# Will this change to a Trainium2 kernel pass its check?

The kernel runs 3 model parts in a row (whispe, codegen350, persimmon) on the 8 cores of one Trainium2 chip. It is written with Tile and Bass and kept as a source tree under src/, which a build step joins into one file. The check builds it, runs it in the instruction-level simulator with the race detector on, and compares the outputs with a reference. The source before the change passes.

## The change

~~~diff
--- a/src/codegen350/attend.py
+++ b/src/codegen350/attend.py
@@ -1,14 +1,14 @@
 from src.codegen350.config import TOKENS
 from src.common.attention import CHUNK, Attention
 from src.common.types import ALU
-BANKS = {"s": (2, 3), "st": (4, 5), "av": 6, "row": 7}
+BANKS = {"s": (2, 3), "st": (4, 5), "av": 6, "row": 6}
 def prepare(k):
     for x in "qkv":
         k.take(f"c.{x}")
     k.live["c.p"] = None
     k.live["c.att"] = Attention(k, "c", TOKENS, True, BANKS)
     k["c.att"].prepare()
-def maxima(k, c):
+def maxima(k, c, fill):
     a = k["c.att"]
     for name in ("c.p", "c.mix"):
         if k.live.get(name) is None:
@@ -17,8 +17,10 @@
     for i in (2 * c, 2 * c + 1):
         for h in range(2):
             a.scores(i, h)
+        fill()
     a.max_row(c)
-def run(k, c):
+    fill()
+def run(k, c, fill):
     a = k["c.att"]
     def emit(h, mixed, rec):
         out = k["c.mix"][64 * h : 64 * h + 64, CHUNK * c : CHUNK * (c + 1)]
@@ -26,5 +28,7 @@
     for pair in range(c + 1):
         for h in range(2):
             a.weights(c, h, pair)
+            fill()
     a.values(c, emit)
+    fill()
 
--- a/src/codegen350/ffn_up.py
+++ b/src/codegen350/ffn_up.py
@@ -1,15 +1,15 @@
 from src.codegen350.config import HIDDEN
-from src.common.ffn import up
+from src.common.ffn import Up
 from src.common.landing import hidden
 from src.common.params import tall_columns
 from src.common.types import ACT
 def load(k):
     tall_columns(k, "c.bup", k.ins["codegen350_b_up"], HIDDEN // 128)
-def run(k, rows, bank):
+def start(k, rows, bank):
     if "c.hid" not in k.live:
         k.take("c.hid")
     def emit(m, out, pre):
         k.nc.scalar.activation(out=out, in_=pre, func=ACT.Gelu_apprx_tanh, bias=k["c.bup"][:, m : m + 1])
     positions = k["c.hid"][:, :, 8 * rows.start : 8 * rows.stop]
-    return up(k, "c_up", hidden(k, "e.h0", 64)[:, :, :, rows], k["c.wup"], positions, bank, 4, emit, later=True)
+    return Up(k, "c_up", hidden(k, "e.h0", 64)[:, :, :, rows], k["c.wup"], positions, bank, 4, emit)
 
--- a/src/codegen350/norm_in.py
+++ b/src/codegen350/norm_in.py
@@ -1,13 +1,13 @@
 from src.codegen350.config import MINE
 from src.common.landing import hidden
-from src.common.norms import normalize
+from src.common.norms import RowNorm
 from src.common.params import columns
 from src.common.transpose import BLOCKS, turn_rows
 def load(k, group):
     columns(k, "c.ga", k.ins["codegen350_g_a"], BLOCKS, group)
     columns(k, "c.ba", k.ins["codegen350_b_a"], BLOCKS, group)
 def norm(k):
-    normalize(k, k.take("c.z"), k["w.total0"], MINE)
+    RowNorm(k, k["w.total0"], MINE).write(k.take("c.z"))
 def send(k, bank):
     own, to = k.take("c.hl"), hidden(k, "e.h0", 64)
     turn_rows(k, "c_turn", bank, own, k["c.z"], MINE, lambda half: k.exchange.gather_blocks(to, own[:], half))
--- a/src/codegen350/plan.py
+++ b/src/codegen350/plan.py
@@ -17,8 +17,8 @@
     Buffer("c.sin", (128, 512), BF16, "start", "c.qkv"),
 ]
 WORK = [
-    Buffer("c.angle", (128, 2, 4, 16), BF16, "start", "w.out"),
-    Buffer("c.wide", (128, 2, 4, 128), BF16, "w.out", "w.out"),
+    Buffer("c.angle", (128, 2, 4, 16), BF16, "start", "w.down"),
+    Buffer("c.wide", (128, 2, 4, 128), BF16, "w.down", "w.down"),
     Buffer("c.z", (64, 1024), BF16, "c.norm", "c.norm"),
     Buffer("c.hl", (128, 8, 64), BF16, "c.norm", "c.attend"),
     Buffer("c.raw", (128, 3, 512), BF16, "c.qkv", "c.qkv"),
--- a/src/codegen350/qkv.py
+++ b/src/codegen350/qkv.py
@@ -4,7 +4,8 @@
 from src.common.landing import hidden
 from src.common.types import PARTS, SLICE
 def project(k, bank):
-    nc, h, scratch, raw = k.nc, hidden(k, "e.h0", 64), k.take("c.turn"), k.take("c.raw")
+    nc, h, raw = k.nc, hidden(k, "e.h0", 64), k.take("c.raw")
+    k.take("c.turn")
     ps = [k.banks.f32(f"c_{x}", bank + i) for i, x in enumerate("qkv")]
     for kb in range(8):
         k.live["c.arrived"] = scale_block(k, h, kb, k["c.ga"], k["c.ba"])
@@ -17,8 +18,11 @@
             nc.vector.tensor_copy(out=own, in_=got)
         else:
             nc.scalar.copy(out=own, in_=got)
-        if x != "v":
-            turn(k, raw[:, i, :], (scratch[:, 2 * i, :], scratch[:, 2 * i + 1, :]), k[f"c.{x}"], bank - 2 + i)
+def turns(k, bank, between):
+    raw, scratch = k["c.raw"], k["c.turn"]
+    for i, x in enumerate("qk"):
+        turn(k, raw[:, i, :], (scratch[:, 2 * i, :], scratch[:, 2 * i + 1, :]), k[f"c.{x}"], bank + i)
+        between()
 def values(k, bank):
     nc, vt, v = k.nc, k.banks.bf16("c_vt", bank, [PARTS, TILES, PARTS]), k["c.v"]
     for j in range(TILES):
--- a/src/common/ffn.py
+++ b/src/common/ffn.py
@@ -4,32 +4,40 @@
     return k.nc.vector.tensor_scalar(
         out=at, in0=at, scalar1=gain[:, kb : kb + 1], scalar2=bias[:, kb : kb + 1], op0=ALU.mult, op1=ALU.add
     )
-def up(k, name, h, w, hid, bank, group, emit, before=None, later=False):
-    stores = []
-    blocks, rows = h.shape[2], h.shape[3]
-    n = 8 * rows
-    per = 512 // n
-    for first in range(0, hid.shape[1], group):
-        ps = k.banks.f32(name, bank + first // per, group // per)
-        at = [ps[:, i // per, n * (i % per) : n * (i % per + 1)] for i in range(group)]
-        for kb in range(blocks):
-            if before and first == 0:
-                before(kb)
-            for i, m in enumerate(range(first, first + group)):
-                k.nc.tensor.matmul(
-                    at[i], lhsT=w[:, kb, PARTS * m : PARTS * (m + 1)], rhs=h[:, :, kb, :],
-                    start=kb == 0 and i % per == 0, stop=kb == blocks - 1, skip_group_check=per > 1,
-                )
-        for i, m in enumerate(range(first, first + group)):
-            own = hid[:, m, :].rearrange("p (j s t) -> p s j t", s=8, t=SLICE)
-            stores.append((m, own, at[i].rearrange("p (s j t) -> p s j t", s=8, t=SLICE)))
-        if not later:
-            while stores:
-                emit(*stores.pop(0))
-    def store():
-        for one in stores:
-            emit(*one)
-    return store
+class Up:
+    def __init__(self, k, name, h, w, hid, bank, group, emit, before=None):
+        self.k, self.name, self.h, self.w, self.hid = k, name, h, w, hid
+        self.bank, self.group, self.emit, self.before = bank, group, emit, before
+        self.ready, self.products = [], self._products()
+    def _products(self):
+        k, h, n, group = self.k, self.h, 8 * self.h.shape[3], self.group
+        per = 512 // n
+        blocks = h.shape[2]
+        for first in range(0, self.hid.shape[1], group):
+            ps = k.banks.f32(self.name, self.bank + first // per, group // per)
+            at = [ps[:, i // per, n * (i % per) : n * (i % per + 1)] for i in range(group)]
+            for kb in range(blocks):
+                if self.before and first == 0:
+                    self.before(kb)
+                for i, m in enumerate(range(first, first + group)):
+                    k.nc.tensor.matmul(
+                        at[i], lhsT=self.w[:, kb, PARTS * m : PARTS * (m + 1)], rhs=h[:, :, kb, :],
+                        start=kb == 0 and i % per == 0, stop=kb == blocks - 1, skip_group_check=per > 1,
+                    )
+                    yield
+            self.ready += [(m, at[m - first]) for m in range(first, first + group)]
+    def step(self, count):
+        for _ in range(count):
+            next(self.products, None)
+    def store(self):
+        split = "p (s j t) -> p s j t"
+        while self.ready:
+            m, pre = self.ready.pop(0)
+            self.emit(m, self.hid[:, m, :].rearrange("p (j s t) -> p s j t", s=8, t=SLICE), pre.rearrange(split, s=8, t=SLICE))
+    def run(self):
+        for _ in self.products:
+            self.store()
+        self.store()
 def down_tile(k, name, bank, pairs, j, out):
     for n in range(out.shape[1] // 512):
         ps, at = k.banks.f32(name, bank + n), slice(512 * n, 512 * (n + 1))
--- a/src/common/norms.py
+++ b/src/common/norms.py
@@ -30,18 +30,19 @@
     k.nc.vector.tensor_scalar(
         out=z[rows, :], in0=x[rows, :], scalar1=mv[rows, i, 0:1], scalar2=rstd[rows, i : i + 1], op0=ALU.subtract, op1=ALU.mult
     )
-def normalize(k, z, ps, rows):
-    nc = k.nc
-    mv = moments(k, [ps[:].rearrange("p a b -> p (a b)")], rows)
-    rstd = inverse_deviation(k, mv, rows)
-    shift = k.small.tile([PARTS, 1], F32, name="ln_shift")
-    nc.vector.scalar_tensor_tensor(
-        out=shift[rows, :], in0=mv[rows, 0, 0:1], scalar=-1.0, in1=rstd[rows, :], op0=ALU.mult, op1=ALU.mult
-    )
-    nc.vector.tensor_scalar(
-        out=z[rows, :CHUNK], in0=ps[rows, 0, :], scalar1=mv[rows, 0, 0:1], scalar2=rstd[rows, :], op0=ALU.subtract, op1=ALU.mult
-    )
-    nc.scalar.activation(out=z[rows, CHUNK:], in_=ps[rows, 1, :], func=ACT.Identity, bias=shift[rows, :], scale=rstd[rows, :])
+class RowNorm:
+    def __init__(self, k, ps, rows):
+        self.k, self.ps, self.rows = k, ps, rows
+        self.mv = moments(k, [ps[:].rearrange("p a b -> p (a b)")], rows)
+        self.rstd = inverse_deviation(k, self.mv, rows)
+    def write(self, z):
+        k, ps, rows, mean, rstd = self.k, self.ps, self.rows, self.mv[self.rows, 0, 0:1], self.rstd[self.rows, :]
+        shift = k.small.tile([PARTS, 1], F32, name="ln_shift")
+        k.nc.vector.scalar_tensor_tensor(out=shift[rows, :], in0=mean, scalar=-1.0, in1=rstd, op0=ALU.mult, op1=ALU.mult)
+        k.nc.vector.tensor_scalar(
+            out=z[rows, :CHUNK], in0=ps[rows, 0, :], scalar1=mean, scalar2=rstd, op0=ALU.subtract, op1=ALU.mult
+        )
+        k.nc.scalar.activation(out=z[rows, CHUNK:], in_=ps[rows, 1, :], func=ACT.Identity, bias=shift[rows, :], scale=rstd)
 def gain_bias(k, out, turned, gain, bias, engine):
     if engine == "act":
         k.nc.scalar.activation(out=out, in_=turned, func=ACT.Identity, bias=bias, scale=gain)
--- a/src/persimmon/norm_in.py
+++ b/src/persimmon/norm_in.py
@@ -1,5 +1,5 @@
 from src.common.landing import hidden
-from src.common.norms import normalize
+from src.common.norms import RowNorm
 from src.common.transpose import BLOCKS, turn_rows
 from src.common.types import BF16, PARTS
 from src.persimmon.config import ROWS
@@ -8,7 +8,7 @@
         t = k.live[f"p.{x}m"] = k.small.tile([PARTS, 2, BLOCKS], BF16, name=f"p_{x}m", bufs=1)
         k.nc.sync.dma_start(out=t[:], in_=k.ins[f"persimmon_{x}_m"].rearrange("(h p k) -> p h k", h=2, k=BLOCKS))
 def norm(k):
-    normalize(k, k.take("p.z"), k[f"c.total{ROWS.start}"], ROWS)
+    RowNorm(k, k[f"c.total{ROWS.start}"], ROWS).write(k.take("p.z"))
 def send(k, bank):
     own, to = k.take("p.zl"), hidden(k, "e.h1", 32)
     turn_rows(k, "p_turn", bank, own, k["p.z"], ROWS, lambda half: k.exchange.gather_blocks(to, own[:], half))
--- a/src/schedule.py
+++ b/src/schedule.py
@@ -58,50 +58,59 @@
     k.consts.selectors()
     w_out.prepare(k)
     w_out.project(k, w.LEAD, 2)
-    warm(k, 7, 10)
-    w_out.norm(k, w.LEAD)
+    warm(k, 7, 12)
+    w_out.measure(k, w.LEAD)
     w_out.send(k, w.LEAD, 4, "e.h0", "w.hl0")
+    w_out.keep(k, w.LEAD)
     w_out.project(k, w.TRAIL, 0)
-    warm(k, 7, 10)
-    w_out.norm(k, w.TRAIL)
-    w_out.send(k, w.TRAIL, 4, "e.h1", "w.hl1")
+    warm(k, 7, 14)
+    w_out.measure(k, w.TRAIL)
+    w_up.start(k, w.LEAD, "e.h0", 4, 2).run()
+    w_out.send(k, w.TRAIL, 2, "e.h1", "w.hl1")
+    w_out.keep(k, w.TRAIL)
+    k.stream.run_behind(p_plan.DOWN_LOADS[:2], k["w.arrived0"])
+    w_down.run(k, LEAD, (2, 4, 6, 2), lambda j: j != 0 and w_down.send(k, 0 if j == 1 else j, j + 1))
     c_rotary.tables(k)
-    w_up.run(k, w.LEAD, "e.h0", 4, 2)
-    k.stream.run_behind(p_plan.DOWN_LOADS[:2], k["w.arrived0"])
-    w_down.run(k, LEAD, (0, 2, 4, 6), lambda j: j != 0 and w_down.send(k, 0 if j == 1 else j, j + 1))
-    w_up.run(k, w.TRAIL, "e.h1", 0, 4, later=True)()
+    trail = w_up.start(k, w.TRAIL, "e.h1", 0, 4)
+    trail.run()
     k.nc.scalar.preload_act_table_set(EXP_SET)
     k.take_rows("w.y", w.MINE)
     w_hand.total(k, w.LEAD, LEAD, 2)
     c_norm.norm(k)
     w_down.run(k, TRAIL, (4, 6), lambda j: None)
     c_norm.send(k, 0)
-    w_down.send(k, 4, 6)
     w_hand.store(k, w.LEAD)
     c_attend.prepare(k)
     k.take_rows("c.y", c.MINE.stop)
-    warm(k, 7, 16)
+    warm(k, 7, 24)
     c_qkv.project(k, 4)
-    store_lead = c_up.run(k, c.LEAD, 0)
-    c_qkv.values(k, 7)
-    c_attend.maxima(k, 1)
-    c_attend.run(k, 1)
-    store_lead()
-    c_down.run(k, C_LEAD, (4, 6))
+    w_down.send(k, 4, 6)
+    lead = c_up.start(k, c.LEAD, 0)
+    lead.step(4)
+    c_qkv.turns(k, 2, lambda: lead.step(10))
+    c_qkv.values(k, 4)
+    fill = lambda: warm(k, 7, 2)
+    c_attend.maxima(k, 1, lambda: lead.step(4))
+    lead.step(32)
+    c_attend.run(k, 1, fill)
+    warm(k, 7, 5)
+    lead.store()
+    c_down.run(k, C_LEAD, (4, 2))
     w_hand.total(k, w.TRAIL, TRAIL, 0)
     w_hand.store(k, w.TRAIL)
+    k.nc.scalar.preload_act_table_set(EXP_SET)
+    c_attend.maxima(k, 0, fill)
+    c_attend.run(k, 0, fill)
+    c_hand.total(k, c.LEAD, C_LEAD, 0)
+    p_norm.norm(k)
+    trail = c_up.start(k, c.TRAIL, 2)
+    trail.step(32)
+    p_norm.send(k, 4)
     w_hand.to_rank0(k, w.LEAD, LEAD)
     w_hand.to_rank0(k, w.TRAIL, TRAIL)
-    k.nc.scalar.preload_act_table_set(EXP_SET)
-    c_attend.maxima(k, 0)
-    c_attend.run(k, 0)
-    c_hand.total(k, c.LEAD, C_LEAD, 0)
-    p_norm.norm(k)
-    store_trail = c_up.run(k, c.TRAIL, 2)
-    p_norm.send(k, 4)
     c_hand.store(k, c.LEAD)
-    store_trail()
-    c_down.run(k, C_TRAIL, (4, 6))
+    trail.store()
+    c_down.run(k, C_TRAIL, (4, 2))
     p_up.prepare(k)
     p_up.run(k, (0,))
     k.stream.run_behind(p_plan.DOWN_LOADS[2:], k["p.arrived"])
--- a/src/whispe/ffn_up.py
+++ b/src/whispe/ffn_up.py
@@ -1,11 +1,11 @@
-from src.common.ffn import scale_block, up
+from src.common.ffn import Up, scale_block
 from src.common.landing import hidden
 from src.common.params import tall_columns
 from src.common.types import ACT
 from src.whispe.config import HIDDEN
 def load(k):
     tall_columns(k, "w.bup", k.ins["whispe_b_up"], HIDDEN // 128)
-def run(k, rows, landing, bank, group, later=False):
+def start(k, rows, landing, bank, group):
     if "w.hid" not in k.live:
         k.take("w.hid")
     h = hidden(k, landing, rows.stop - rows.start)
@@ -14,5 +14,5 @@
     def before(kb):
         k.live[f"w.arrived{rows.start}"] = scale_block(k, h, kb, k["w.gm"], k["w.bm"])
     positions = k["w.hid"][:, :, 8 * rows.start : 8 * rows.stop]
-    return up(k, "w_up", h, k["w.wup"], positions, bank, group, emit, before, later)
+    return Up(k, "w_up", h, k["w.wup"], positions, bank, group, emit, before)
 
--- a/src/whispe/out_proj.py
+++ b/src/whispe/out_proj.py
@@ -1,5 +1,5 @@
 from src.common.landing import hidden, mixed
-from src.common.norms import normalize
+from src.common.norms import RowNorm
 from src.common.params import add_row, columns, row
 from src.common.transpose import BLOCKS, turn_rows
 from src.common.types import ALU
@@ -21,12 +21,14 @@
         nc.tensor.matmul(out, lhsT=k.consts.ident[:, rows], rhs=k["w.xl"][:, cols], start=False, stop=False)
         for r in range(8):
             nc.tensor.matmul(out, lhsT=mixg[:, r, :], rhs=wo[:, r, cols], start=False, stop=r == 7)
-def norm(k, rows):
-    normalize(k, k["w.z"], k[f"w.sum{rows.start}"], rows)
+def measure(k, rows):
+    k.live[f"w.norm{rows.start}"] = RowNorm(k, k[f"w.sum{rows.start}"], rows)
 def send(k, rows, bank, landing, hl):
-    own, ps = k.take(hl), k[f"w.sum{rows.start}"][rows].rearrange("p a b -> p (a b)")
-    to = hidden(k, landing, rows.stop - rows.start)
+    k[f"w.norm{rows.start}"].write(k["w.z"])
+    own, to = k.take(hl), hidden(k, landing, rows.stop - rows.start)
     turn_rows(k, "w_turn2", bank, own, k["w.z"], rows, lambda half: k.exchange.gather_blocks(to, own[:], half))
+def keep(k, rows):
+    ps = k[f"w.sum{rows.start}"][rows].rearrange("p a b -> p (a b)")
     k.nc.scalar.copy(out=k["w.hi"][rows, :], in_=ps)
     k.nc.vector.tensor_tensor(out=k["w.lo"][rows, :], in0=ps, in1=k["w.hi"][rows, :], op=ALU.subtract)
 
~~~

## Review

The diff reorders emission in src/schedule.py and changes two buffer spans in src/codegen350/plan.py: c.angle from "start".."w.out" to "start".."w.down", c.wide from "w.out".."w.out" to "w.down".."w.down". In what order do the take calls, the PSUM bank numbers and the stage marks stand in src/schedule.py around the changed hunk?

~~~text
$ cat -n src/schedule.py | sed -n '40,119p'
40	    w_norm.load(k)
41	    for one in (w_qkv.load, w_out.load, w_hand.load, c_norm.load, c_hand.load, p_finish.load):
42	        one(k, group)
43	    k.stream.small(k.nc.scalar, group)
44	    k.nc.scalar.preload_act_table_set(EXP_SET)
45	    k.stream.run(w_plan.LOADS + c_plan.LOADS)
46	    for one in (w_up.load, c_up.load, p_up.load):
47	        one(k)
48	    w_attend.prepare(k)
49	    k.take_rows("w.xl", w.MINE)
50	    k.consts.late()
51	def run(k):
52	    w_norm.run(k, w_qkv.Projections(k).step)
53	    k.stream.run(p_plan.UP_LOADS)
54	    k.local_rows(k["w.xl"], k.ins["whispe_x"], w.TILES)
55	    c_rotary.load(k)
56	    p_norm.load(k)
57	    w_attend.run(k)
58	    k.consts.selectors()
59	    w_out.prepare(k)
60	    w_out.project(k, w.LEAD, 2)
61	    warm(k, 7, 10)
62	    w_out.norm(k, w.LEAD)
63	    w_out.send(k, w.LEAD, 4, "e.h0", "w.hl0")
64	    w_out.project(k, w.TRAIL, 0)
65	    warm(k, 7, 10)
66	    w_out.norm(k, w.TRAIL)
67	    w_out.send(k, w.TRAIL, 4, "e.h1", "w.hl1")
68	    c_rotary.tables(k)
69	    w_up.run(k, w.LEAD, "e.h0", 4, 2)
70	    k.stream.run_behind(p_plan.DOWN_LOADS[:2], k["w.arrived0"])
71	    w_down.run(k, LEAD, (0, 2, 4, 6), lambda j: j != 0 and w_down.send(k, 0 if j == 1 else j, j + 1))
72	    w_up.run(k, w.TRAIL, "e.h1", 0, 4, later=True)()
73	    k.nc.scalar.preload_act_table_set(EXP_SET)
74	    k.take_rows("w.y", w.MINE)
75	    w_hand.total(k, w.LEAD, LEAD, 2)
76	    c_norm.norm(k)
77	    w_down.run(k, TRAIL, (4, 6), lambda j: None)
78	    c_norm.send(k, 0)
79	    w_down.send(k, 4, 6)
80	    w_hand.store(k, w.LEAD)
81	    c_attend.prepare(k)
82	    k.take_rows("c.y", c.MINE.stop)
83	    warm(k, 7, 16)
84	    c_qkv.project(k, 4)
85	    store_lead = c_up.run(k, c.LEAD, 0)
86	    c_qkv.values(k, 7)
87	    c_attend.maxima(k, 1)
88	    c_attend.run(k, 1)
89	    store_lead()
90	    c_down.run(k, C_LEAD, (4, 6))
91	    w_hand.total(k, w.TRAIL, TRAIL, 0)
92	    w_hand.store(k, w.TRAIL)
93	    w_hand.to_rank0(k, w.LEAD, LEAD)
94	    w_hand.to_rank0(k, w.TRAIL, TRAIL)
95	    k.nc.scalar.preload_act_table_set(EXP_SET)
96	    c_attend.maxima(k, 0)
97	    c_attend.run(k, 0)
98	    c_hand.total(k, c.LEAD, C_LEAD, 0)
99	    p_norm.norm(k)
100	    store_trail = c_up.run(k, c.TRAIL, 2)
101	    p_norm.send(k, 4)
102	    c_hand.store(k, c.LEAD)
103	    store_trail()
104	    c_down.run(k, C_TRAIL, (4, 6))
105	    p_up.prepare(k)
106	    p_up.run(k, (0,))
107	    k.stream.run_behind(p_plan.DOWN_LOADS[2:], k["p.arrived"])
108	    c_hand.total(k, c.TRAIL, C_TRAIL, 6)
109	    c_hand.store(k, c.TRAIL)
110	    p_up.run(k, (1,))
111	    c_hand.to_rank0(k, c.LEAD, C_LEAD)
112	    c_hand.to_rank0(k, c.TRAIL, C_TRAIL)
113	    p_down.run(k)
114	    p_finish.run(k)
~~~

src/schedule.py lines 58 to 79 showed the old order: c_rotary.tables at 68, both w_up runs at 69 and 72, c_norm.norm at 76. The stage marks do not stand there. From the plan.py hunk: which buffers in src/codegen350/plan.py carry which first and last stage?

~~~text
$ cat -n src/codegen350/plan.py | sed -n '1,50p'
1	from src.common.arena import Buffer
2	from src.common.stream import Load, blocked, tall, whole
3	from src.common.types import AXES, BF16
4	SHARDS = {
5	    "codegen350_w_q": (None, AXES), "codegen350_w_k": (None, AXES), "codegen350_w_v": (None, AXES),
6	    "codegen350_w_o": (AXES, None), "codegen350_w_up": (None, AXES), "codegen350_b_up": (AXES,),
7	    "codegen350_w_down": (AXES, None),
8	}
9	WEIGHTS = [
10	    Buffer("c.wq", (128, 8, 128), BF16, "start", "c.qkv"),
11	    Buffer("c.wk", (128, 8, 128), BF16, "start", "c.qkv"),
12	    Buffer("c.wv", (128, 8, 128), BF16, "start", "c.qkv"),
13	    Buffer("c.wo", (128, 1024), BF16, "start", "c.late"),
14	    Buffer("c.wup", (128, 8, 512), BF16, "start", "c.late"),
15	    Buffer("c.wdn", (128, 4, 1024), BF16, "start", "c.late"),
16	    Buffer("c.cos", (128, 512), BF16, "start", "c.qkv"),
17	    Buffer("c.sin", (128, 512), BF16, "start", "c.qkv"),
18	]
19	WORK = [
20	    Buffer("c.angle", (128, 2, 4, 16), BF16, "start", "w.out"),
21	    Buffer("c.wide", (128, 2, 4, 128), BF16, "w.out", "w.out"),
22	    Buffer("c.z", (64, 1024), BF16, "c.norm", "c.norm"),
23	    Buffer("c.hl", (128, 8, 64), BF16, "c.norm", "c.attend"),
24	    Buffer("c.raw", (128, 3, 512), BF16, "c.qkv", "c.qkv"),
25	    Buffer("c.turn", (128, 4, 512), BF16, "c.qkv", "c.qkv"),
26	    Buffer("c.q", (128, 2, 512), BF16, "w.late", "c.late"),
27	    Buffer("c.k", (128, 2, 512), BF16, "w.late", "c.late"),
28	    Buffer("c.v", (128, 2, 4, 128), BF16, "w.late", "c.late"),
29	    Buffer("c.p", (128, 2, 2, 4, 256), BF16, "c.attend", "c.late"),
30	    Buffer("c.mix", (128, 512), BF16, "c.attend", "c.late"),
31	    Buffer("c.hid", (128, 4, 512), BF16, "c.up", "c.late"),
32	    Buffer("c.part", (128, 4, 1024), BF16, "c.down", "c.late"),
33	    Buffer("c.y", (128, 1024), BF16, "w.late", "p.finish"),
34	]
35	LOADS = [
36	    Load("c.wq", whole, blocked("codegen350_w_q")),
37	    Load("c.wk", whole, blocked("codegen350_w_k")),
38	    Load("c.wv", whole, blocked("codegen350_w_v")),
39	    Load("c.wup", whole, blocked("codegen350_w_up")),
40	    Load("c.wo", whole, lambda ins: ins["codegen350_w_o"][:, :]),
41	    Load("c.wdn", whole, tall("codegen350_w_down")),
42	]
~~~

Lines 20 to 33 show c.raw and c.turn ending at c.qkv and c.hid starting at c.up, while the changed schedule takes c.hid in c_up.start before c_qkv.turns uses raw and turn. Following Buffer and k.take: which stage list exists, which Buffers of w and p does src/ declare, and who defines take, take_rows and Arena?

~~~text
$ grep -rnE 'Buffer\("w\.|Buffer\("p\.|STAGES|def take|class (Arena|Buffer|Banks)|def place|"w\.late"\,$' src
src/main.py:26:        k = Kit(tc, tc.nc, ins, outs, Arena(sbuf, schedule.buffers(TABLES), schedule.STAGES), Banks(psum), small)
src/schedule.py:27:STAGES = (
src/common/kit.py:15:    def take(self, name):
src/common/kit.py:18:    def take_rows(self, name, used):
src/common/arena.py:6:class Buffer:
src/common/arena.py:35:class Arena:
src/common/arena.py:40:    def take(self, name):
src/common/banks.py:4:class Banks:
src/whispe/plan.py:10:    Buffer("w.wq", (128, 8, 128), BF16, "start", "w.qkv"),
src/whispe/plan.py:11:    Buffer("w.wk", (128, 8, 128), BF16, "start", "w.qkv"),
src/whispe/plan.py:12:    Buffer("w.wv", (128, 8, 128), BF16, "start", "w.values"),
src/whispe/plan.py:13:    Buffer("w.wo", (128, 8, 1024), BF16, "start", "w.out"),
src/whispe/plan.py:14:    Buffer("w.wup", (128, 8, 512), BF16, "start", "w.late"),
src/whispe/plan.py:15:    Buffer("w.wdn", (128, 4, 1024), BF16, "start", "w.late"),
src/whispe/plan.py:18:    Buffer("w.x", (128, 6, 1024), BF16, "start", "w.norm"),
src/whispe/plan.py:19:    Buffer("w.xl", (128, 1024), BF16, "start", "w.out"),
src/whispe/plan.py:20:    Buffer("w.junk", (128, 1024), BF16, "start", "w.norm"),
src/whispe/plan.py:21:    Buffer("w.h", (128, 8, 768), BF16, "w.norm", "w.values"),
src/whispe/plan.py:22:    Buffer("w.q", (128, 2, 768), BF16, "start", "w.attend"),
src/whispe/plan.py:23:    Buffer("w.k", (128, 2, 768), BF16, "start", "w.attend"),
src/whispe/plan.py:24:    Buffer("w.v", (128, 2, 6, 128), BF16, "start", "w.attend"),
src/whispe/plan.py:25:    Buffer("w.p", (128, 2, 2, 6, 256), BF16, "w.attend", "w.attend"),
src/whispe/plan.py:26:    Buffer("w.mix", (128, 768), BF16, "w.attend", "w.out"),
src/whispe/plan.py:27:    Buffer("w.hi", (128, 1024), BF16, "w.out", "w.last"),
src/whispe/plan.py:28:    Buffer("w.lo", (128, 1024), BF16, "w.out", "w.last"),
src/whispe/plan.py:29:    Buffer("w.z", (96, 1024), BF16, "w.out", "w.out"),
src/whispe/plan.py:30:    Buffer("w.hl0", (128, 8, 64), BF16, "w.out", "w.late"),
src/whispe/plan.py:31:    Buffer("w.hl1", (128, 8, 32), BF16, "w.out", "w.late"),
src/whispe/plan.py:32:    Buffer("w.hid", (128, 4, 768), BF16, "w.up", "w.late"),
src/whispe/plan.py:33:    Buffer("w.part", (128, 6, 1024), BF16, "w.down", "w.late"),
src/whispe/plan.py:34:    Buffer("w.y", (128, 1024), BF16, "w.hand", "c.late"),
src/persimmon/plan.py:10:    Buffer("p.z", (64, 1024), BF16, "p.norm", "p.norm"),
src/persimmon/plan.py:11:    Buffer("p.zl", (128, 8, 32), BF16, "p.norm", "p.up"),
src/persimmon/plan.py:12:    Buffer("p.h", (128, 16, 256), BF16, "p.up", "p.up"),
src/persimmon/plan.py:13:    Buffer("p.relu", (128, 2, 256), F32, "p.up", "p.up"),
src/persimmon/plan.py:14:    Buffer("p.hid", (128, 8, 256), BF16, "p.up", "p.down"),
src/persimmon/plan.py:15:    Buffer("p.part", (128, 2, 2048), BF16, "p.down", "p.finish"),
src/persimmon/plan.py:16:    Buffer("p.y", (64, 2048), BF16, "p.finish", "p.finish"),
src/build.py:181:    def place(name):
~~~

The grep listed the Buffers with literal names of w and p, with w.wup ending at w.late, and placed the Arena at src/common/arena.py line 35 and STAGES at src/schedule.py line 27. It did not print the stage order. How does Arena place a Buffer, and what does take do?

~~~text
$ cat -n src/common/arena.py | sed -n '1,75p'
1	from dataclasses import dataclass
2	from concourse import mybir
3	ALIGN = 64
4	LIMIT = 190 * 1024
5	@dataclass(frozen=True)
6	class Buffer:
7	    name: str
8	    shape: tuple
9	    dtype: object
10	    born: str
11	    dies: str
12	    @property
13	    def size(self):
14	        n = 4 if self.dtype == mybir.dt.float32 else 2
15	        for d in self.shape[1:]:
16	            n *= d
17	        return -(-n // ALIGN) * ALIGN
18	def pack(buffers, stages):
19	    at = {s: i for i, s in enumerate(stages)}
20	    placed, where = [], {}
21	    for b in buffers:
22	        lo, hi = at[b.born], at[b.dies]
23	        assert lo <= hi, f"{b.name} dies before it is born"
24	        busy = sorted((o, o + s) for o, s, l, h in placed if l <= hi and lo <= h)
25	        spot = 0
26	        for start, end in busy:
27	            if start - spot >= b.size:
28	                break
29	            spot = max(spot, end)
30	        assert spot + b.size <= LIMIT, f"{b.name}: no room at {spot} for {b.size} bytes"
31	        assert b.name not in where, f"{b.name} is listed twice"
32	        placed.append((spot, b.size, lo, hi))
33	        where[b.name] = spot
34	    return where
35	class Arena:
36	    def __init__(self, pool, buffers, stages):
37	        self.pool = pool
38	        self.buffers = {b.name: b for b in buffers}
39	        self.where = pack(buffers, stages)
40	    def take(self, name):
41	        b = self.buffers[name]
42	        return self.pool.tile(list(b.shape), b.dtype, offset=self.where[name], name=name.replace(".", "_"))
~~~

The function pack, arena.py lines 18 to 34, lays buffers first-fit, letting two share bytes only when their stage intervals are disjoint; take merely asks the pool for a tile at that offset. From arena.py's stages argument and main.py line 26: what are STAGES, and in what order does schedule.buffers list the Buffers?

~~~text
$ cat -n src/schedule.py | sed -n '22,42p'
22	from src.whispe import hand_over as w_hand
23	from src.whispe import norm_in as w_norm
24	from src.whispe import out_proj as w_out
25	from src.whispe import plan as w_plan
26	from src.whispe import qkv as w_qkv
27	STAGES = (
28	    "start", "w.norm", "w.qkv", "w.values", "w.attend", "w.out", "w.up", "w.down", "w.hand", "c.norm", "w.late", "c.qkv", 
29	    "c.attend", "c.up", "c.down", "w.last", "c.hand", "p.norm", "c.late", "p.up", "p.down", "p.finish", "end",
30	)
31	LEAD, TRAIL = range(4), range(4, 6)
32	C_LEAD, C_TRAIL = range(2, 4), range(2)
33	def shards():
34	    return {**w_plan.SHARDS, **c_plan.SHARDS, **p_plan.SHARDS}
35	def buffers(tables):
36	    weights = [*w_plan.WEIGHTS, *c_plan.WEIGHTS, *p_plan.WEIGHTS]
37	    return [*tables, *landing.BUFFERS, *weights, *w_plan.WORK, *c_plan.WORK, *p_plan.WORK]
38	def load(k):
39	    group = []
40	    w_norm.load(k)
41	    for one in (w_qkv.load, w_out.load, w_hand.load, c_norm.load, c_hand.load, p_finish.load):
42	        one(k, group)
~~~

STAGES put c.qkv before c.up, w.late before c.qkv and w.out before w.up; the packing order is tables, landing.BUFFERS, weights, then w, c and p WORK. Hazards: c.hid or w.part on c.raw or c.turn, w.hid on w.z, PSUM reuse, and c_down's new banks. Which further Buffers, landing or tables or p weights, does src/ declare?

~~~text
$ grep -rnE 'Buffer\(f?"?([^wcp"]|p\.w|.*\{)|Buffer\([a-z]|BUFFERS|TABLES|tables =|^WEIGHTS|\[$|for .* in .*Buffer' src
src/main.py:13:TABLES = [
src/main.py:14:    Buffer("k.ident", (128, 128), BF16, "start", "end"),
src/main.py:15:    Buffer("k.select", (128, 6, 96), BF16, "start", "end"),
src/main.py:16:    Buffer("k.swap", (128, 128), BF16, "start", "end"),
src/main.py:17:    Buffer("k.mask_q", (128, 128), BF16, "start", "end"),
src/main.py:18:    Buffer("k.mask_k", (128, 128), BF16, "start", "end"),
src/main.py:19:    Buffer("k.ones", (128, 512), BF16, "start", "end"),
src/main.py:20:    Buffer("k.rows", ROWS_SHAPE, BF16, "start", "end"),
src/main.py:26:        k = Kit(tc, tc.nc, ins, outs, Arena(sbuf, schedule.buffers(TABLES), schedule.STAGES), Banks(psum), small)
src/schedule.py:37:    return [*tables, *landing.BUFFERS, *weights, *w_plan.WORK, *c_plan.WORK, *p_plan.WORK]
src/common/landing.py:3:BUFFERS = [
src/common/landing.py:4:    Buffer("e.mix", (128, 768), BF16, "start", "end"),
src/common/landing.py:5:    Buffer("e.h0", (128, 4096), BF16, "start", "end"),
src/common/landing.py:6:    Buffer("e.h1", (128, 2048), BF16, "start", "end"),
src/common/landing.py:7:    Buffer("e.got", (128, 6144), BF16, "start", "end"),
src/common/landing.py:12:    for b in BUFFERS:
src/common/landing.py:16:    return [k[b.name][:] for b in BUFFERS] + [k[name][:, :, :] for name in BOXES]
src/whispe/plan.py:9:WEIGHTS = [
src/whispe/plan.py:17:WORK = [
src/whispe/plan.py:36:LOADS = [
src/persimmon/plan.py:5:WEIGHTS = [
src/persimmon/plan.py:6:    *(Buffer(f"p.wup{i}", (128, 4, 1024), BF16, "w.qkv", "p.up") for i in range(4)),
src/persimmon/plan.py:7:    *(Buffer(f"p.wdn{i}", (128, 2, 2048), BF16, ("w.up", "p.up")[i // 2], "p.down") for i in range(4)),
src/persimmon/plan.py:9:WORK = [
src/codegen350/plan.py:9:WEIGHTS = [
src/codegen350/plan.py:19:WORK = [
src/codegen350/plan.py:35:LOADS = [
~~~

main.py 13 to 20, landing.py 3 to 7 and persimmon/plan.py 6 to 7 were listed. Counting from the first weight, w.hid fills 16384..22528, c.raw and c.turn 16384..23552, c.hid 25600..29696 inside dead w.wup. From c_up's trail.step(32): how many blocks has the hidden view of e.h0, who reads c.hid, and where do row and av act?

~~~text
$ grep -rnE 'def hidden|rearrange\("p \(|c\.hid|HIDDEN =|^(LEAD|TRAIL|MINE|ROWS|TOKENS)|banks\[|"row"|"av"|def warm|down_tile\(|C_TRAIL' src
src/schedule.py:31:LEAD, TRAIL = range(4), range(4, 6)
src/schedule.py:32:C_LEAD, C_TRAIL = range(2, 4), range(2)
src/schedule.py:104:    c_down.run(k, C_TRAIL, (4, 6))
src/schedule.py:108:    c_hand.total(k, c.TRAIL, C_TRAIL, 6)
src/schedule.py:112:    c_hand.to_rank0(k, c.TRAIL, C_TRAIL)
src/common/params.py:2:ROWS = {
src/common/params.py:5:ROWS_SHAPE = (65, 2048)
src/common/transpose.py:12:        k.nc.vector.tensor_copy(out=out[:, at, :], in_=ps[:, 0, : n * BLOCKS // 2].rearrange("p (b t) -> p b t", t=n))
src/common/transpose.py:15:def warm(k, bank, count):
src/common/landing.py:18:    return k["e.mix"][:, 8 * lo : 8 * hi].rearrange("p (r c) -> p r c", r=8)
src/common/landing.py:19:def hidden(k, name, rows):
src/common/landing.py:20:    return k[name][:, : 64 * rows].rearrange("p (r b c) -> p r b c", r=8, b=8)
src/common/consts.py:35:        by_row = self.ident[:].rearrange("p (r t) -> p t r", t=SLICE)
src/common/attention.py:15:        return self.banks[ring][at % len(self.banks[ring])]
src/common/attention.py:35:        ps = k.banks.f32(f"{self.tag}_row", self.banks["row"])
src/common/attention.py:36:        rows = ps[HEAD : HEAD + 1, 0, :].rearrange("p (h n) -> p h n", h=2)
src/common/attention.py:63:        ps = k.banks.f32(f"{self.tag}_av", self.banks["av"])
src/common/attention.py:64:        out = ps[:, 0, :].rearrange("p (h n) -> p h n", h=2)
src/common/ffn.py:24:            own = hid[:, m, :].rearrange("p (j s t) -> p s j t", s=8, t=SLICE)
src/common/ffn.py:25:            stores.append((m, own, at[i].rearrange("p (s j t) -> p s j t", s=8, t=SLICE)))
src/common/ffn.py:33:def down_tile(k, name, bank, pairs, j, out):
src/whispe/ffn_down.py:8:        down_tile(k, "w_down", banks[n % len(banks)], pairs, j, k["w.part"][:, j, :])
src/whispe/config.py:1:TOKENS = 768
src/whispe/config.py:3:HIDDEN = 512
src/whispe/config.py:4:LEAD = slice(0, 64)
src/whispe/config.py:5:TRAIL = slice(64, 96)
src/whispe/config.py:6:MINE = 96
src/whispe/attend.py:6:BANKS = {"s": (0, 2), "st": (4, 5), "av": 6, "row": 7}
src/whispe/attend.py:17:    view = side.rearrange("p (s j t) -> p j s t", s=8, t=16)
src/whispe/qkv.py:32:    got = ps[:, 0, : 2 * PARTS].rearrange("p (i n) -> p i n", i=2)
src/persimmon/down.py:10:            down_tile(k, "p_down", 4 + 2 * half if j == 0 else 2 * half, pairs, j, part[:, j, cols])
src/persimmon/ffn_up.py:10:    out = k["p.h"][:, kb, :].rearrange("p (s c) -> p s c", s=8)
src/persimmon/ffn_up.py:35:            nc.vector.tensor_tensor(out=hid[:, m, :].rearrange("p (j s t) -> p s j t", s=8, t=SLICE), in0=r, in1=r, op=ALU.mult)
src/persimmon/config.py:1:TOKENS = 256
src/persimmon/config.py:5:HIDDEN = 1024
src/persimmon/config.py:7:ROWS = slice(32, 64)
src/codegen350/down.py:7:    pairs = [(k["c.mix"], k["c.wo"])] + [(k["c.hid"][:, m, :], k["c.wdn"][:, m, :]) for m in range(4)]
src/codegen350/down.py:9:        down_tile(k, "c_down", banks[n], pairs, j, part[:, j, :])
src/codegen350/ffn_up.py:9:    if "c.hid" not in k.live:
src/codegen350/ffn_up.py:10:        k.take("c.hid")
(50 lines in all)
~~~

landing.py line 20 gives blocks = 8, so one group of four yields 8 x 4 = 32 products, and step(32) halts at the last yield, before ready is filled: trail.store() would emit nothing; down.py line 7 reads c.hid. From attention.py 35 and 63, printed there: does one bank 6 for row and av lose a live tile?

~~~text
$ cat -n src/common/attention.py | sed -n '24,84p'
24	        tile = slice(i * PARTS, (i + 1) * PARTS)
25	        live = min(n, PARTS * (i + 1)) if self.causal else n
26	        for b in range(self.wide):
27	            keys = slice(b * n, b * n + live)
28	            nc.tensor.matmul(ps[:, b, :live], lhsT=self.q[:, h, tile], rhs=self.kk[:, h, keys], start=True, stop=not self.causal)
29	        if self.causal:
30	            nc.tensor.matmul(ps[:, 0, tile], lhsT=k.consts.ident[:], rhs=k["k.mask_q"][:], start=False, stop=True)
31	        out = self.nmax[c][:, h, i % 2 : i % 2 + 1]
32	        nc.vector.tensor_reduce(out=out, in_=ps[:, :, :live], axis=AXIS.XY, op=ALU.max, negate=True)
33	    def max_row(self, c):
34	        k, at = self.k, slice(c * CHUNK, (c + 1) * CHUNK)
35	        ps = k.banks.f32(f"{self.tag}_row", self.banks["row"])
36	        rows = ps[HEAD : HEAD + 1, 0, :].rearrange("p (h n) -> p h n", h=2)
37	        for h in range(2):
38	            for i in range(2):
39	                out = rows[:, h, i * PARTS : (i + 1) * PARTS]
40	                k.nc.tensor.matmul(out, lhsT=self.nmax[c][:, h, i : i + 1], rhs=k.consts.ident[:], start=True, stop=True)
41	        k.nc.vector.tensor_copy(out=self.q[HEAD : HEAD + 1, :, at], in_=rows)
42	    def weights(self, c, h, pair):
43	        k, nc = self.k, self.k.nc
44	        ps = k.banks.f32(f"{self.tag}_st", self._next("st"))
45	        for n in range(2):
46	            i = 2 * pair + n
47	            lo = PARTS if self.causal and i == 2 * c + 1 else 0
48	            masked = self.causal and i >= 2 * c
49	            tile, at = slice(i * PARTS, (i + 1) * PARTS), ps[:, 0, CHUNK * n + lo : CHUNK * (n + 1)]
50	            queries = slice(c * CHUNK + lo, (c + 1) * CHUNK)
51	            nc.tensor.matmul(at, lhsT=self.kk[:, h, tile], rhs=self.q[:, h, queries], start=True, stop=not masked)
52	            if masked:
53	                nc.tensor.matmul(at[:, :PARTS], lhsT=k.consts.ident[:], rhs=k["k.mask_k"][:], start=False, stop=True)
54	        out = self.p[:, c % 2, h, 2 * pair : 2 * pair + 2, :].rearrange("p a n -> p (a n)")
55	        cut = CHUNK + PARTS if self.causal and pair == c else None
56	        if cut:
57	            nc.scalar.activation(out=out[:, :CHUNK], in_=ps[:, 0, :CHUNK], func=ACT.Exp, scale=SCALE)
58	            nc.scalar.activation(out=out[:, cut:], in_=ps[:, 0, cut:], func=ACT.Exp, scale=SCALE)
59	        else:
60	            nc.scalar.activation(out=out, in_=ps[:, 0, :], func=ACT.Exp, scale=SCALE)
61	    def values(self, c, emit):
62	        k, nc, last = self.k, self.k.nc, self.keys(c) - 1
63	        ps = k.banks.f32(f"{self.tag}_av", self.banks["av"])
64	        out = ps[:, 0, :].rearrange("p (h n) -> p h n", h=2)
65	        rec = k.small.tile([PARTS, CHUNK], F32, name=f"{self.tag}_rec")
66	        for h in range(2):
67	            for i in range(last + 1):
68	                lo = PARTS if self.causal and i == last else 0
69	                nc.tensor.matmul(
70	                    out[:, h, lo:], lhsT=self.v[:, h, i, :], rhs=self.p[:, c % 2, h, i, lo:], start=i == 0, stop=i == last
71	                )
72	        for h in range(2):
73	            mine, other = slice(HEAD * h, HEAD * h + HEAD), slice(HEAD - HEAD * h, PARTS - HEAD * h)
74	            nc.scalar.activation(out=rec[mine, :], in_=out[other, h, :], func=ACT.Ln)
75	        nc.scalar.activation(out=rec[:], in_=rec[:], func=ACT.Exp, scale=-1.0)
76	        for h in range(2):
77	            mine = slice(HEAD * h, HEAD * h + HEAD)
78	            emit(h, out[mine, h, :], rec[mine, :])
79	    def prepare(self):
80	        nc = self.k.nc
81	        nc.gpsimd.memset(self.q[HEAD:, :, :], 0.0)
82	        nc.gpsimd.memset(self.kk[HEAD:, :, :], 0.0)
83	        nc.gpsimd.memset(self.kk[HEAD : HEAD + 1, :, :], 1.0)
84	        nc.gpsimd.memset(self.v[:, 0, :, HEAD:], 1.0)
~~~

attention.py shows row read to its end at line 41 by the copy to q before line 63 takes av, so the shared bank 6 loses no live tile. The trail half of c.hid thus stays unstored. From the read of c.hid at down.py line 7: how do the library and simulator treat a read of bytes that a tile's instructions never wrote?

~~~text
$ grep -rnE '[Uu]ninit|[Uu]nwritten|never written|not written|before (it is |being )?written|no writer|stale|another tensor' lib/concourse
(library or docs, not printed)
~~~

The matches show a check_uninitialized_reads option at timeline_sim.py line 176 and a comment at 287 on CoreSim's callers, but not whether bytes left by an earlier tile count as initialised. Grepping that option's name and the tracking words under lib/concourse: where is each byte's writer kept, and which error does a read of another tensor's bytes give?

~~~text
$ grep -rnE 'check_uninitialized|uninitialized_read|[Uu]ninitialized (read|memory)|clobber.*(tensor|tile)|overwritten by (another|a different)|owner.*(tensor|byte)|(read|reads) .*(other|another|wrong|previous) (tensor|tile)' lib/concourse
(library or docs, not printed)
~~~

The matches do not locate per-byte bookkeeping; bass_interp_rust.pyi lines 453 to 465 say that by default a read of unwritten bytes or of another tensor's bytes raises. From down.py line 7, printed as reader of c.hid: which j does C_TRAIL pass, and does each tile read all four m with nothing testing whether store ran?

~~~text
$ cat -n src/codegen350/down.py | sed -n '1,16p'
1	from src.common.ffn import down_tile
2	from src.common.finish import send_partial
3	def run(k, tiles, banks):
4	    if "c.part" not in k.live:
5	        k.take("c.part")
6	    part = k["c.part"]
7	    pairs = [(k["c.mix"], k["c.wo"])] + [(k["c.hid"][:, m, :], k["c.wdn"][:, m, :]) for m in range(4)]
8	    for n, j in enumerate(tiles):
9	        down_tile(k, "c_down", banks[n], pairs, j, part[:, j, :])
10	        send_partial(k, k["e.got"][:, 1024 * j : 1024 * (j + 1)], part[:, j, :])
~~~

The option's stub in bass_interp_rust.pyi settled that the simulator raises; it did not say whether Tile's build objects sooner. From the same unstored half of c.hid: does lib/concourse hold a build-time complaint about a tile region that is read before any instruction writes it?

~~~text
$ grep -rnE '(read|reads|reading|used|consumed) before|read-before-write|no prior writ|without (a|any) (prior )?writ|has no (producer|writer)|never (been )?(wrote|written)' lib/concourse
(library or docs, not printed)
~~~

down.py lines 7 to 10 read all four m of c.hid for each j in tiles, and nothing there tests for a store; the j of C_TRAIL, range(2), comes from schedule.py line 32. The last grep printed no build-time complaint about reading unwritten tile bytes. Does the check stop on the unstored trail half of c.hid, as a bad read?

## Verdict

1. The change turns up into class Up, whose products come from a generator; stores need self.ready, filled after the kb loop.
2. Before, ffn.py lines 23 to 25 queued the stores of c_up's trail during up, and store_trail() at schedule.py 103 emitted them.
3. Now c_up's trail does step(32). landing.py line 20 gives 8 blocks; c.hid has 4 columns, group 4: 8 x 4 = 32 yields. The 32nd next stops at the last yield, before self.ready is filled. trail.store() finds nothing. The lead receives 4 + 2 x 10 + 3 x 4 + 32 = 68 steps, so it finishes.
4. down.py lines 7 to 10 still read c.hid for C_TRAIL, range(2). The likely unwritten bytes are in the trail half of c.hid; the whole of c.hid lies at 25600..29696 from the first weight, inside w.wup's 22528..30720 by the packing of arena.py. The simulator's default raises on unwritten or another tensor's bytes; the grep printed no earlier build refusal.
5. Closed: row and av on bank 6, since attention.py line 41 reads row before line 63 takes av; c.hid against c.raw and c.turn, 16384..23552; w.hid at 16384..22528 against w.z at 1536..3584; w.part at 105984..118272 against c.raw and c.turn.
6. Open, not read: exchange semaphores for the moved w_down.send and to_rank0, and banks (4, 2) of c_down. These weigh less than step 4. Outcome: bad read.

Forecast: bad read.

## The check

~~~text
tile_stack_whispe_codegen350_persimmon.py: 41 modules, 1229 lines
E   concourse.bass_interp.WorkerFailure: Worker process crashed during simulation: 1 (exit code 1), 2 (exit code 1), 3 (exit code 1), 4 (exit code 1), 5 (exit code 1), 6 (exit code 1), 7 (exit code 1)
E   Worker 1 raised RuntimeError: Attempt to read data for sbuf tensor c_hid_1228 (id: 106) accessed memory that's potentially conflicting with
E     - w_wup_172 (debug: Some(OpDebugInfo(OpDebugInfoData { op_name: None, tensorizer_id: None, filename: Some("tile_stack_whispe_codegen350_persimmon.py"), lineno: Some(45), bass_funcname: Some("common_arena__Arena.take"), kernel_name: Some("test_tile_stack_whispe_codegen350_persimmon:timed_kernel"), 
E    [len(self.mem_ids) = 126]
E   caused by RuntimeError: in instruction I-3024: OpDebugInfo(OpDebugInfoData { op_name: None, tensorizer_id: None, filename: Some("tile_stack_whispe_codegen350_persimmon.py"), lineno: Some(471), bass_funcname: Some("common_ffn__down_tile"), kernel_name: Some("test_tile_stack_whispe_codegen350_persimmon:timed_kernel"), 
E   (The other workers' errors are in this exception's `raised`, and on stderr.)
1 failed
~~~

## Finding the cause

Reading c_hid in down_tile met w_wup's bytes. The worker output names instruction I-3024, but not which half of c.hid; step(32) against 32 yields points to the trail half. From those two: how do the lines of the changed src/common/ffn.py stand, from the yield to the append to ready and the store?

~~~text
$ cat -n src/common/ffn.py | sed -n '7,52p'
7	class Up:
8	    def __init__(self, k, name, h, w, hid, bank, group, emit, before=None):
9	        self.k, self.name, self.h, self.w, self.hid = k, name, h, w, hid
10	        self.bank, self.group, self.emit, self.before = bank, group, emit, before
11	        self.ready, self.products = [], self._products()
12	    def _products(self):
13	        k, h, n, group = self.k, self.h, 8 * self.h.shape[3], self.group
14	        per = 512 // n
15	        blocks = h.shape[2]
16	        for first in range(0, self.hid.shape[1], group):
17	            ps = k.banks.f32(self.name, self.bank + first // per, group // per)
18	            at = [ps[:, i // per, n * (i % per) : n * (i % per + 1)] for i in range(group)]
19	            for kb in range(blocks):
20	                if self.before and first == 0:
21	                    self.before(kb)
22	                for i, m in enumerate(range(first, first + group)):
23	                    k.nc.tensor.matmul(
24	                        at[i], lhsT=self.w[:, kb, PARTS * m : PARTS * (m + 1)], rhs=h[:, :, kb, :],
25	                        start=kb == 0 and i % per == 0, stop=kb == blocks - 1, skip_group_check=per > 1,
26	                    )
27	                    yield
28	            self.ready += [(m, at[m - first]) for m in range(first, first + group)]
29	    def step(self, count):
30	        for _ in range(count):
31	            next(self.products, None)
32	    def store(self):
33	        split = "p (s j t) -> p s j t"
34	        while self.ready:
35	            m, pre = self.ready.pop(0)
36	            self.emit(m, self.hid[:, m, :].rearrange("p (j s t) -> p s j t", s=8, t=SLICE), pre.rearrange(split, s=8, t=SLICE))
37	    def run(self):
38	        for _ in self.products:
39	            self.store()
40	        self.store()
41	def down_tile(k, name, bank, pairs, j, out):
42	    for n in range(out.shape[1] // 512):
43	        ps, at = k.banks.f32(name, bank + n), slice(512 * n, 512 * (n + 1))
44	        for i, (left, right) in enumerate(pairs):
45	            k.nc.tensor.matmul(
46	                ps[:, 0, :], lhsT=left[:, PARTS * j : PARTS * (j + 1)], rhs=right[:, at], start=i == 0, stop=i == len(pairs) - 1
47	            )
48	        if n % 2:
49	            k.nc.scalar.copy(out=out[:, at], in_=ps[:, 0, :])
50	        else:
51	            k.nc.vector.tensor_copy(out=out[:, at], in_=ps[:, 0, :])
~~~

The lines of ffn.py show yield at 27 inside the kb loop and the append to ready at 28 behind that loop, so a 33rd next is needed to reach 28. From that: with one more step for the trail in src/schedule.py, does the store emit its four activations before c_down reads c_hid, and does the check then pass?

The worker raised on a read for tensor c_hid whose bytes were last written through w_wup, in down_tile, whose matmul stands at ffn.py lines 45 to 47. In ffn.py, line 27 yields after each matmul and line 28 fills self.ready only once the kb loop is over. The c.TRAIL products are 8 kb times 4 m, 32 yields, so the change's trail.step(32) in src/schedule.py leaves the generator at its 32nd yield. trail.store() then finds self.ready empty at line 34 and emits no Gelu into the trail half of c.hid. c_down for C_TRAIL reads that half, which still holds the weights of w.wup. The lead gets 68 steps, so its line 28 runs. A 33rd step resumes the generator past the last yield without adding a matmul.

~~~diff
--- a/src/schedule.py
+++ b/src/schedule.py
@@ -104,7 +104,7 @@
     c_hand.total(k, c.LEAD, C_LEAD, 0)
     p_norm.norm(k)
     trail = c_up.start(k, c.TRAIL, 2)
-    trail.step(32)
+    trail.step(33)
     p_norm.send(k, 4)
     w_hand.to_rank0(k, w.LEAD, LEAD)
     w_hand.to_rank0(k, w.TRAIL, TRAIL)
~~~

The read of c_hid on bytes of w_wup should no longer occur, and the check likely passes. The remaining risk is the moved sends, whose exchange semaphores and landing boxes were not read; a failure there would carry another message.

~~~text
tile_stack_whispe_codegen350_persimmon.py: 41 modules, 1229 lines
Relative error of output 0 in the simulator: 3.464e-03
Relative error of output 1 in the simulator: 4.918e-03
Relative error of output 2 in the simulator: 5.700e-03
1 passed
~~~

## Why

In src/common/ffn.py, Up._products yields after each matmul (line 27) and fills self.ready after the kb loop (line 28). For the c.TRAIL rows, 8 blocks kb times 4 values of m make 32 yields, so trail.step(32) in src/schedule.py stops at the last yield with self.ready empty. trail.store() then emits nothing into c.hid, and c_down for C_TRAIL reads it through down_tile. The changed run stopped at a read of c_hid in down_tile, on bytes potentially conflicting with w_wup. That message does not name the half of c.hid; with only trail.step(32) changed to trail.step(33), the check passed, which ties the failure to the trail's missing step. In these runs and in the source before, the check passed where the c.TRAIL outputs were queued before their store was called, and failed where that queue was still empty.

Read before the verdict: src/schedule.py:40-119, src/codegen350/plan.py:1-50, src/common/arena.py:1-75, src/schedule.py:22-42, src/common/attention.py:24-84, src/codegen350/down.py:1-16.
